# Will this change to a Trainium2 kernel pass its check?

The kernel runs 3 model parts in a row (bertb, ebf, cerebras) on the 8 cores of one Trainium2 chip. It is written with Tile and Bass and kept as a source tree under src/, which a build step joins into one file. The check builds it, runs it in the instruction-level simulator with the race detector on, and compares the outputs with a reference. The source before the change passes.

## The change

~~~diff
--- a/src/bertb/attention.py
+++ b/src/bertb/attention.py
@@ -1,35 +1,118 @@
 from src.bertb.config import HD, QT, TOKENS
 from src.common import constants
-from src.common.arena import BankRing
 from src.common.linear import cuts
-from src.common.softmax import exp_rows, transpose_probs, weighted_rows
-from src.common.types import ALU, BF16, PARTS
-def emit(p, cols, part):
-    qT, kA, kB, qB = (p.get("bertb." + k) for k in ("qT", "kA", "kB", "qB"))
-    mix, stage, half = p.new("bertb.mix_" + part.name), p.new("bertb.stage_" + part.name), part.half
-    rings = dict(s=BankRing(p.arena, [0, 3], "s"), t=BankRing(p.arena, [6], "pt"), o=BankRing(p.arena, [7], "o"))
+from src.common.types import ALU, AF, AX, BF16, F32, PARTS
+NEAR = 8
+class Unit:
+    def __init__(self, part, head, tile):
+        self.part, self.head, self.tile = part, head, tile
+        self.outs = [tile, tile + part.half] if head else [tile]
+        self.stage = None if head else tile
+def units(part, lo=0, hi=None):
+    out = []
     for t in range(part.tiles):
-        if t < half:
-            at = (part.at + t) * PARTS
-            unit(p, rings, qB[:, at : at + PARTS], kB, 64, [mix[:, j, 64:] for j in (t, t + half)])
-        at = part.lo + t * PARTS
-        unit(p, rings, qT[:, at : at + PARTS], kA, 0, [mix[:, t, :64]])
-        to_stage(p, cols, rings["o"], mix[:, t, :], stage[:, t * PARTS : (t + 1) * PARTS], constants.EVEN_LOW if t < half else constants.ODD_LOW)
-def unit(p, rings, q, k, at, outs):
-    v = p.get("bertb.v")
-    s = rings["s"].next([1536])
-    for lo, hi in cuts(TOKENS):
-        p.pe.matmul(s[:, lo:hi], lhsT=q, rhs=k[:, lo:hi], start=True, stop=True)
-    probs, pT = p.new("bertb.p"), p.new("bertb.pT")
-    inv = exp_rows(p, probs[:], s[:, :TOKENS], PARTS)
-    for lo, hi, engine in ((0, 4, "dve"), (4, 10, "act")):
-        transpose_probs(p, rings["t"], probs, pT[:, lo:hi, :], PARTS, PARTS, range(lo, hi), engine)
-    o = rings["o"].next([HD])
-    weighted_rows(p, o[:], lambda i: pT[:, i, :], lambda i: v[:, i, at : at + HD], QT)
-    for out in outs:
-        p.dve.tensor_scalar(out=out, in0=o[:], scalar1=inv, scalar2=None, op0=ALU.mult)
-def to_stage(p, cols, ring, mix, out, keep):
-    ps = ring.next([PARTS], BF16)
-    p.pe.transpose(ps[:], mix, p.get("ident")[:])
-    p.dve.tensor_scalar(out=out, in0=ps[:], scalar1=cols.col(p, "v"), scalar2=constants.mask(p, keep), op0=ALU.add, op1=ALU.mult)
+        out += [Unit(part, 1, t)] if t < part.half else []
+        out.append(Unit(part, 0, t))
+    return out[lo:hi]
+class Pipeline:
+    def __init__(self, p, s, cols, todo):
+        self.p, self.s, self.cols, self.todo, self.n = p, s, cols, todo, len(todo)
+        self.q = (p.get("bertb.qT"), p.get("bertb.qB"))
+        self.k, self.v = (p.get("bertb.kA"), p.get("bertb.kB")), p.get("bertb.v")
+        self.sets = [p.arena.banks(3 * i, [1536], name="scores") for i in range(2)]
+        self.near = p.arena.banks(6, [NEAR, PARTS], BF16, name="near")
+        self.last = p.arena.banks(7, [8, PARTS], BF16, name="last")
+        self.far, self.out, self.flat = self.last[:, 0:2, :], self.last[:, 4, :].bitcast(F32), self.last[:, 6, :]
+        self.probs = [p.new("bertb.p") for _ in range(3)]
+        self.pT = [p.new("bertb.pT") for _ in range(2)]
+        self.stats = p.new("bertb.stats")
+        self.scored, self.topped, self.exped, self.turned, self.copied, self.mixed, self.put = ({} for _ in range(7))
+        self.flipped, self.staged = {}, {}
+    def tiles(self):
+        own = [self.near, self.last, self.stats, *self.sets, *self.probs, *self.pT, *self.q, *self.k, self.v]
+        return [t[:] for t in own + [self.p.get(key) for key in ("ident", "masks", "bertb.cols")]]
+    def stat(self, u, i):
+        return self.stats[:, 3 * (u % 4) + i : 3 * (u % 4) + i + 1]
+    def scores(self, u):
+        p, s, unit = self.p, self.s, self.todo[u]
+        at = (unit.part.at + unit.tile) * PARTS if unit.head else unit.part.lo + unit.tile * PARTS
+        s.wait("pe", self.exped.get(u - 2))
+        for lo, hi in cuts(TOKENS):
+            inst = p.pe.matmul(self.sets[u % 2][:, lo:hi], lhsT=self.q[unit.head][:, at : at + PARTS], rhs=self.k[unit.head][:, lo:hi], start=True, stop=True)
+        self.scored[u] = s.post("pe", inst)
+    def top(self, u):
+        self.s.wait("dve", self.scored[u])
+        inst = self.p.dve.tensor_reduce(out=self.stat(u, 0), in_=self.sets[u % 2][:, :TOKENS], axis=AX.X, op=ALU.max, negate=True)
+        self.topped[u] = self.s.post("dve", inst)
+    def exp(self, u):
+        self.s.wait("act", self.topped[u], self.turned.get(u - 3))
+        inst = self.p.act.activation(self.probs[u % 3][:], self.sets[u % 2][:, :TOKENS], AF.Exp, bias=self.stat(u, 0), scale=1.0, accum_out=self.stat(u, 1))
+        self.exped[u] = self.s.post("act", inst)
+    def turn(self, u):
+        p, s = self.p, self.s
+        s.wait("pe", self.exped[u], self.copied.get((u - 1, "dve")), self.put.get(u - 2), self.staged.get(u - 3))
+        for i in range(NEAR, QT):
+            inst = p.pe.transpose(self.far[:, i - NEAR, :], self.probs[u % 3][:, i * PARTS : (i + 1) * PARTS], p.get("ident")[:])
+        far = s.post("pe", inst)
+        s.wait("pe", self.copied.get((u - 1, "act")))
+        for i in range(NEAR):
+            inst = p.pe.transpose(self.near[:, i, :], self.probs[u % 3][:, i * PARTS : (i + 1) * PARTS], p.get("ident")[:])
+        self.turned[u] = s.post("pe", inst)
+        self.turned[u, "far"] = far
+    def copy_near(self, u):
+        self.s.wait("act", self.turned[u], self.mixed.get(u - 2))
+        inst = self.p.act.copy(self.pT[u % 2][:, :NEAR, :], self.near[:])
+        self.copied[u, "act"] = self.s.post("act", inst)
+    def copy_far(self, u):
+        self.s.wait("dve", self.turned[u, "far"], self.mixed.get(u - 1), self.flipped.get(u - 2))
+        inst = self.p.dve.tensor_copy(self.pT[u % 2][:, NEAR:, :], self.far)
+        self.copied[u, "dve"] = self.s.post("dve", inst)
+    def mix(self, u):
+        p, s, lo = self.p, self.s, HD * self.todo[u].head
+        s.wait("pe", self.copied[u, "act"], self.copied[u, "dve"], self.put.get(u - 1), self.staged.get(u - 2))
+        for i in range(QT):
+            inst = p.pe.matmul(self.out, lhsT=self.pT[u % 2][:, i, :], rhs=self.v[:, i, lo : lo + HD], start=i == 0, stop=i == QT - 1)
+        self.mixed[u] = s.post("pe", inst)
+    def divide(self, u):
+        p, s, unit = self.p, self.s, self.todo[u]
+        mix, lo = p.get("bertb.mix_" + unit.part.name), HD * unit.head
+        s.wait("dve", self.exped[u])
+        inv = s.post("dve", p.dve.reciprocal(self.stat(u, 2), self.stat(u, 1)))
+        s.wait("dve", self.mixed[u], inv, self.flipped.get(u - 1))
+        for t in unit.outs:
+            inst = p.dve.tensor_scalar(out=mix[:, t, lo : lo + HD], in0=self.out, scalar1=self.stat(u, 2), scalar2=None, op0=ALU.mult)
+        self.put[u] = s.post("dve", inst)
+    def flip(self, u):
+        p, s, unit = self.p, self.s, self.todo[u]
+        if unit.stage is None:
+            return
+        s.wait("pe", self.put[u], self.staged.get(u - 1))
+        inst = p.pe.transpose(self.flat, p.get("bertb.mix_" + unit.part.name)[:, unit.stage, :], p.get("ident")[:])
+        self.flipped[u] = s.post("pe", inst)
+    def stage(self, u):
+        p, s, unit = self.p, self.s, self.todo[u]
+        if unit.stage is None:
+            return
+        stage, t = p.get("bertb.stage_" + unit.part.name), unit.stage
+        keep = constants.mask(p, constants.EVEN_LOW if t < unit.part.half else constants.ODD_LOW)
+        s.wait("dve", self.flipped[u], self.mixed.get(u + 1))
+        inst = p.dve.tensor_scalar(out=stage[:, t * PARTS : (t + 1) * PARTS], in0=self.flat, scalar1=self.cols.col(p, "v"), scalar2=keep, op0=ALU.add, op1=ALU.mult)
+        self.staged[u] = s.post("dve", inst)
+    def run(self):
+        steps = ((self.scores, 2), (self.copy_near, -1), (self.copy_far, -1), (self.divide, -2), (self.stage, -3),
+                 (self.turn, 0), (self.mix, -1), (self.flip, -2), (self.exp, 1), (self.top, 2))
+        for step in range(-2, self.n + 3):
+            for do, ahead in steps:
+                if 0 <= step + ahead < self.n:
+                    do(step + ahead)
+def emit(p, cols, lanes, todo, name):
+    with lanes.section(name) as s:
+        pipe = Pipeline(p, s, cols, todo)
+        pipe.run()
+        s.finish(pipe.tiles(), s.last())
+        for part in {u.part.name for u in todo}:
+            mine = [u for u in range(len(todo)) if todo[u].part.name == part]
+            marks = [m for u in mine for m in (pipe.staged.get(u), pipe.put[u])]
+            last = max(m for m in marks if m is not None)
+            s.finish([p.get(f"bertb.{key}_{part}")[:] for key in ("mix", "stage")], [last])
 
--- a/src/bertb/plan.py
+++ b/src/bertb/plan.py
@@ -49,7 +49,8 @@
         add(name, [TOKENS], "b.load", "b.mix")
     add("qB", [TOKENS // 2], "b.qkv", "b.mix")
     add("v", [QT, 128], "b.qkv", "b.mix")
-    add("p", [TOKENS], "b.attn", "b.mix", slots=2)
+    add("p", [TOKENS], "b.attn", "b.mix", slots=3)
+    add("stats", [12], "b.attn", "b.mix", F32)
     add("pT", [QT, 128], "b.attn", "b.mix", slots=2)
     add("gain", [D], "b.qkv", "b.head")
     add("bias", [D], "b.qkv", "b.head")
--- a/src/schedule.py
+++ b/src/schedule.py
@@ -16,6 +16,7 @@
 from src.cerebras import tables as cerebras_tables
 from src.common import constants
 from src.common.arena import Arena, BankRing, Buf
+from src.common.lanes import Lanes
 from src.common.program import Program
 from src.common.stream import SLOTS, Stream
 from src.common.types import BF16
@@ -78,14 +79,17 @@
     bertb_load.transpose(p, narrow)
     cols.turn(p, 7)
     bertb_qkv.emit(p, cols, narrow)
-    r = bertb_mix.open_round(p)
+    r, lanes = bertb_mix.open_round(p), Lanes(p, "bertb")
     all_cols[1].turn(p, 7)
     all_cols[2].turn(p, 7)
     ebf_front.clear_queries(p)
     ebf_front.diagonals(p, all_cols[1])
-    bertb_attention.emit(p, cols, MAIN)
+    for part in (MAIN, HEAD):
+        p.new("bertb.mix_" + part.name)
+        p.new("bertb.stage_" + part.name)
+    todo = bertb_attention.units(MAIN) + bertb_attention.units(HEAD)
+    bertb_attention.emit(p, cols, lanes, todo, "attention")
     bertb_mix.send(p, r, MAIN)
-    bertb_attention.emit(p, cols, HEAD)
     bertb_mix.send(p, r, HEAD)
     r.close()
     bertb_qkv.spread_norm_rows(p, bank, narrow)
~~~

## Review

The change rewrites src/bertb/attention.py as a hand-ordered pipeline over a Lanes section with explicit post and wait marks, and the changed src/schedule.py imports src/common/lanes.py. The first question is what section, post, wait, last and finish do in that file, and how many semaphores and increments they use.

~~~text
$ cat -n src/common/lanes.py | sed -n '1,38p'
1	class Lanes:
2	    def __init__(self, p, name, engines=("pe", "dve", "act")):
3	        self.p = p
4	        self.sems = {e: p.tc.alloc_semaphore(f"{name}_{e}") for e in engines}
5	        self.handles = {"pe": p.pe, "dve": p.dve, "act": p.act, "pool": p.pool, "sp": p.sp}
6	    def section(self, name):
7	        return Section(self, name)
8	class Section:
9	    def __init__(self, lanes, name):
10	        self.lanes, self.count, self.seen, self.done = lanes, dict.fromkeys(lanes.sems, 0), {}, {}
11	        self.guard = lanes.p.tc.tile_critical(name=name, done=self.done)
12	    def __enter__(self):
13	        self.marker = self.guard.__enter__()
14	        return self
15	    def __exit__(self, *args):
16	        if args[0] is None:
17	            for e, n in self.count.items():
18	                if n:
19	                    self.done.setdefault((self.lanes.sems[e], n), [])
20	        return self.guard.__exit__(*args)
21	    def post(self, engine, inst):
22	        self.count[engine] += 1
23	        inst.then_inc(self.lanes.sems[engine], 1)
24	        return engine, self.count[engine]
25	    def wait(self, engine, *marks):
26	        need = {}
27	        for mark in marks:
28	            if mark is not None:
29	                need[mark[0]] = max(need.get(mark[0], 0), mark[1])
30	        for e, n in need.items():
31	            if self.seen.get((engine, e), 0) < n:
32	                self.seen[engine, e] = n
33	                self.lanes.handles[engine].wait_ge(self.lanes.sems[e], n)
34	    def last(self):
35	        return [(e, n) for e, n in self.count.items() if n]
36	    def finish(self, tiles, marks):
37	        for e, n in marks:
38	            self.done.setdefault((self.lanes.sems[e], n), []).extend(tiles)
~~~

Lanes holds one semaphore per engine, counts increments per section, skips a wait that the same engine already met, and hands a done table to tile_critical. The next question is what src/schedule.py runs ahead of the attention phase.

~~~text
$ cat -n src/schedule.py | sed -n '1,80p'
1	from src.bertb import attention as bertb_attention
2	from src.bertb import ffn as bertb_ffn
3	from src.bertb import load as bertb_load
4	from src.bertb import mix as bertb_mix
5	from src.bertb import out as bertb_out
6	from src.bertb import plan as bertb_plan
7	from src.bertb import qkv as bertb_qkv
8	from src.bertb.config import HEAD, MAIN
9	from src.cerebras import attention as cerebras_attention
10	from src.cerebras import ffn as cerebras_ffn
11	from src.cerebras import front as cerebras_front
12	from src.cerebras import mix as cerebras_mix
13	from src.cerebras import out as cerebras_out
14	from src.cerebras import plan as cerebras_plan
15	from src.cerebras import qkv as cerebras_qkv
16	from src.cerebras import tables as cerebras_tables
17	from src.common import constants
18	from src.common.arena import Arena, BankRing, Buf
19	from src.common.program import Program
20	from src.common.stream import SLOTS, Stream
21	from src.common.types import BF16
22	from src.ebf import attention as ebf_attention
23	from src.ebf import front as ebf_front
24	from src.ebf import gate as ebf_gate
25	from src.ebf import kv as ebf_kv
26	from src.ebf import merge as ebf_merge
27	from src.ebf import mlp as ebf_mlp
28	from src.ebf import out as ebf_out
29	from src.ebf import plan as ebf_plan
30	STAGES = ["b.load", "b.qkv", "b.attn", "b.mix", "b.ffn", "e.front", "e.kv", "e.gate", "e.attn", "e.merge", "e.mlp"]
31	STAGES += ["c.front", "c.qkv", "c.attn", "c.mix", "c.ffn", "b.head", "c.out"]
32	def hand_over():
33	    return [
34	        Buf("y0.main", [768], BF16, "b.ffn", "e.merge", parts=96),
35	        Buf("y0.head", [768], BF16, "c.front", "b.head", parts=64),
36	        Buf("y1.own", [768], BF16, "e.mlp", "c.front", parts=96),
37	    ]
38	def all_loads():
39	    heads, wo, ffn = cerebras_plan.loads()
40	    again = bertb_plan.loads("h")
41	    return bertb_plan.loads() + ebf_plan.loads() + again[:2] + heads + again[2:6] + wo + again[6:] + ffn
42	def run(tc, ins, outs):
43	    cols = [bertb_plan.columns(), ebf_plan.columns(), cerebras_plan.columns()]
44	    banks = [bertb_plan.row_bank(), ebf_plan.row_bank(), cerebras_plan.row_bank()]
45	    bufs = constants.bufs(STAGES[0], STAGES[-1]) + Stream.bufs(STAGES[0], STAGES[-1]) + hand_over()
46	    bufs += bertb_plan.bufs() + ebf_plan.bufs() + cerebras_plan.bufs()
47	    for x in (*cols, *banks):
48	        bufs += x.bufs()
49	    arena = Arena(tc, STAGES, bufs)
50	    with tc.sbuf_pool(name="small", bufs=6) as small, tc.sbuf_pool(name="arena", bufs=1) as sbuf, tc.psum_pool(name="banks", bufs=1) as psum:
51	        arena.open(sbuf, psum)
52	        p = Program(tc, ins, outs, arena)
53	        p.small = small
54	        stream = Stream(p, all_loads())
55	        narrow, wide = BankRing(arena, [0, 1, 2, 3], "n"), BankRing(arena, [4, 6], "w")
56	        layers(p, stream, cols, banks, narrow, wide)
57	def layers(p, stream, cols, banks, narrow, wide):
58	    load(p, stream, cols, banks)
59	    bertb(p, stream, cols[0], banks[0], cols, narrow, wide)
60	    ebf(p, stream, cols[1], banks[1], narrow, wide)
61	    cerebras(p, stream, cols, banks, narrow, wide)
62	def load(p, stream, cols, banks):
63	    bertb_load.inputs(p)
64	    p.read_index()
65	    bertb_load.projections(p)
66	    constants.emit(p)
67	    cols[0].load(p, p.sp)
68	    constants.load_masks(p)
69	    bertb_qkv.clear(p)
70	    for b in banks:
71	        b.emit(p, p.pool)
72	    cols[1].load(p, p.pool)
73	    stream.start(4)
74	    cols[2].load(p, p.sp)
75	    bertb_load.residuals(p)
76	    stream.start(SLOTS - 4)
77	def bertb(p, stream, cols, bank, all_cols, narrow, wide):
78	    bertb_load.transpose(p, narrow)
79	    cols.turn(p, 7)
80	    bertb_qkv.emit(p, cols, narrow)
~~~

The lanes.py lines left open how the library reads the done table. This grep asks which pages in docs describe critical sections and the done table.

~~~text
$ grep -rnE 'tile_critical|done=|critical section' docs
(library or docs, not printed)
~~~

The changed code places banks with arena.banks at fixed indexes and tiles with p.new. The question is how src/common/arena.py places banks, dtypes and slots, and how ring indexes advance.

~~~text
$ cat -n src/common/arena.py | sed -n '1,64p'
1	from src.common.types import BANK, F32, PARTS, width
2	SBUF_BYTES = 192 * 1024 - 512
3	class Buf:
4	    def __init__(self, key, free, dtype, first, last, parts=PARTS, slots=1, at=None):
5	        self.key, self.free, self.dtype, self.parts, self.slots, self.at = key, list(free), dtype, parts, slots, at
6	        self.first, self.last = first, last
7	        size = width(dtype)
8	        for n in free:
9	            size *= n
10	        self.slot_bytes = -(-size // 32) * 32
11	        self.bytes = self.slot_bytes * slots
12	class Arena:
13	    def __init__(self, tc, stages, bufs):
14	        self.tc, self.order = tc, {name: i for i, name in enumerate(stages)}
15	        self.bufs, self.turn, self.live = {}, {}, {}
16	        for b in bufs:
17	            assert b.key not in self.bufs, b.key
18	            self.bufs[b.key] = b
19	        self._place()
20	    def _life(self, b):
21	        return self.order[b.first], self.order[b.last]
22	    def _place(self):
23	        placed = [b for b in self.bufs.values() if b.at is not None]
24	        todo = [b for b in self.bufs.values() if b.at is None]
25	        span = lambda b: self._life(b)[1] - self._life(b)[0] + 1
26	        for b in sorted(todo, key=lambda b: (-span(b) // 6, -b.bytes)):
27	            s, e = self._life(b)
28	            assert s <= e, b.key
29	            taken = sorted((o.at, o.at + o.bytes) for o in placed if self._life(o)[0] <= e and s <= self._life(o)[1])
30	            at = 0
31	            for lo, hi in taken:
32	                if at + b.bytes <= lo:
33	                    break
34	                at = max(at, hi)
35	            assert at + b.bytes <= SBUF_BYTES, f"no room for {b.key}: {at + b.bytes} of {SBUF_BYTES}\n{self.table()}"
36	            b.at = at
37	            placed.append(b)
38	    def table(self):
39	        rows = sorted((b for b in self.bufs.values() if b.at is not None), key=lambda b: (self._life(b)[0], b.at))
40	        return "\n".join(f"{b.key:24s} {b.at:7d} +{b.bytes:6d} {b.first}..{b.last}" for b in rows)
41	    def open(self, sbuf, psum):
42	        self.sbuf, self.psum = sbuf, psum
43	    def new(self, key):
44	        b = self.bufs[key]
45	        turn = self.turn[key] = (self.turn.get(key, -1) + 1) % b.slots
46	        name = key.replace(".", "_")
47	        t = self.sbuf.tile([b.parts, *b.free], b.dtype, name=f"{name}_{turn}", offset=b.at + turn * b.slot_bytes)
48	        self.live[key] = t
49	        return t
50	    def get(self, key):
51	        return self.live[key]
52	    def banks(self, bank, free, dtype=F32, parts=PARTS, name="ps"):
53	        size = width(dtype)
54	        for n in free:
55	            size *= n
56	        assert bank * BANK + size <= 8 * BANK, (name, bank, free)
57	        return self.psum.tile([parts, *free], dtype, name=f"{name}_b{bank}", offset=bank * BANK)
58	class BankRing:
59	    def __init__(self, arena, banks, name):
60	        self.arena, self.list, self.name, self.n = arena, list(banks), name, 0
61	    def next(self, free, dtype=F32, parts=PARTS):
62	        bank = self.list[self.n % len(self.list)]
63	        self.n += 1
64	        return self.arena.banks(bank, free, dtype, parts, f"{self.name}{len(free)}")
~~~

The arena lines put scores at banks 0 and 3, near at bank 6 and last at bank 7. The docs grep pointed to programming-models/02-tile.md lines 118 to 160. The question is how entry and done accesses are ordered.

~~~text
$ cat -n docs/trainium-docs/programming-models/02-tile.md | sed -n '116,172p'
(library or docs, not printed)
~~~

With done= given, the Tile page leaves the order inside the body to the kernel, has Tile hold a body instruction behind prior use of its tensors, and keeps later code that depends on how the body used a listed tile back until the listed values are reached. The arena lines show slots rotating by p.new and get returning the live tile. The question is what src/bertb/plan.py holds for the lifetimes, slots and dtypes of p, pT, mix and stage.

~~~text
$ cat -n src/bertb/plan.py | sed -n '1,64p'
1	import concourse.bass as bass
2	from src.bertb.config import D, FC, HEAD, KC, MAIN, QT, TOKENS
3	from src.common.arena import Buf
4	from src.common.columns import Columns, whole
5	from src.common.rowbank import RowBank
6	from src.common.stream import Load, cols_source, rows_source
7	from src.common.types import BF16, F32
8	def pair_row(name):
9	    def source(p):
10	        v = p.ins[name]
11	        own = v[bass.ds(p.pid * 64, 64)].rearrange("(c f) -> c f", c=1)
12	        shared = v[bass.ds(p.pair * 64 + 512, 64)].rearrange("(c f) -> c f", c=1)
13	        return [(slice(0, 64), own), (slice(64, 128), shared)]
14	    return source
15	def columns():
16	    cols = Columns("bertb", "b.load", "b.load", "b.head")
17	    for name in ("q", "k", "v"):
18	        cols.add(name, 1, pair_row(f"bertb_b_{name}"))
19	    cols.add("g_a", KC, whole("bertb_g_a"))
20	    cols.add("b_a", KC, whole("bertb_b_a"))
21	    cols.add("b_up", FC, whole("bertb_b_up"))
22	    return cols
23	def row_bank():
24	    bank = RowBank("bertb.bias_rows", D, "b.load", "b.head")
25	    for name in ("b_o", "b_down", "g_m", "b_m"):
26	        bank.add(name, "bertb_" + name, 0, D)
27	    return bank
28	def wo_source(half):
29	    def source(p):
30	        src, r0 = p.ins["bertb_w_o"], 4 * half
31	        out = [((slice(0, 64), slice(None), slice(None)), src[r0 * 64 : (r0 + 4) * 64, :].rearrange("(r d) n -> d r n", d=64))]
32	        shared = src[512 + r0 * 32 : 512 + r0 * 32 + 128, :].rearrange("(r d) n -> d r n", d=64)
33	        return out + [((slice(64, 128), slice(odd, 4, 2), slice(None)), shared) for odd in range(2)]
34	    return source
35	def loads(tag=""):
36	    out = [Load(f"bertb.wo{i}{tag}", [4, D], wo_source(i)) for i in range(2)]
37	    out += [Load(f"bertb.up{i}{tag}", [KC, D], cols_source("bertb_w_up", i * D, D)) for i in range(4)]
38	    out += [Load(f"bertb.down{i}{tag}", [KC, D], rows_source("bertb_w_down", i * KC, KC)) for i in range(4)]
39	    return out
40	def bufs():
41	    b = []
42	    def add(key, free, first, last, dtype=BF16, **kw):
43	        b.append(Buf("bertb." + key, free, dtype, first, last, **kw))
44	    add("x", [QT, D], "b.load", "b.load")
45	    add("xT", [KC, TOKENS], "b.load", "b.qkv")
46	    for name in ("wq", "wk", "wv"):
47	        add(name, [KC, 128], "b.load", "b.qkv")
48	    for name in ("qT", "kA", "kB"):
49	        add(name, [TOKENS], "b.load", "b.mix")
50	    add("qB", [TOKENS // 2], "b.qkv", "b.mix")
51	    add("v", [QT, 128], "b.qkv", "b.mix")
52	    add("p", [TOKENS], "b.attn", "b.mix", slots=2)
53	    add("pT", [QT, 128], "b.attn", "b.mix", slots=2)
54	    add("gain", [D], "b.qkv", "b.head")
55	    add("bias", [D], "b.qkv", "b.head")
56	    for part, late, end in ((MAIN, "b.mix", "b.ffn"), (HEAD, "c.front", "b.head")):
57	        name = part.name
58	        add("mix_" + name, [part.tiles, 128], "b.attn", "b.mix")
59	        add("stage_" + name, [part.tiles * 128], "b.attn", "b.mix")
60	        add("mixT_" + name, [8, part.rows], "b.mix", end)
61	        add("x_" + name, [D], "b.load", end, parts=part.rows)
62	        for key, free, dtype in (("z_", [D], BF16), ("hT_", [KC, part.rows], BF16), ("hid_", [FC, part.rows], BF16), ("t_", [D], F32)):
63	            add(key + name, free, late, end, dtype, parts=part.rows if key in ("z_", "t_") else 128)
64	    return b
~~~

The changed tiles method fetches the key bertb.cols, and stage reads cols.col. The question is which keys src/common/columns.py creates.

~~~text
$ cat -n src/common/columns.py | sed -n '1,42p'
1	from src.common.arena import Buf
2	from src.common.types import BF16, F32, PARTS
3	class Columns:
4	    def __init__(self, key, first, ready, last):
5	        self.key, self.first, self.ready, self.last, self.at, self.loads, self.n = key, first, ready, last, {}, [], 0
6	    def add(self, name, chunks, source):
7	        if self.n % PARTS + chunks > PARTS:
8	            self.n += PARTS - self.n % PARTS
9	        self.at[name] = self.n
10	        self.loads.append((self.n, chunks, source))
11	        self.n += chunks
12	    def blocks(self):
13	        return -(-self.n // PARTS)
14	    def bufs(self):
15	        return [
16	            Buf(self.key + ".rows", [self.blocks(), PARTS], BF16, self.first, self.ready),
17	            Buf(self.key + ".cols", [self.blocks(), PARTS], F32, self.first, self.last),
18	        ]
19	    def load(self, p, queue):
20	        rows = p.new(self.key + ".rows")
21	        p.pool.memset(rows[:], 0.0)
22	        for at, chunks, source in self.loads:
23	            lo = at % PARTS
24	            for part, src in source(p):
25	                dst = rows[lo : lo + chunks, at // PARTS, part] if part else rows[lo : lo + chunks, at // PARTS, :]
26	                queue.dma_start(out=dst, in_=src)
27	    def turn(self, p, bank):
28	        rows, cols = p.get(self.key + ".rows"), p.new(self.key + ".cols")
29	        for b in range(self.blocks()):
30	            ps = p.arena.banks(bank, [PARTS], BF16, name="cols")
31	            p.pe.transpose(ps[:], rows[:, b, :], p.get("ident")[:])
32	            p.dve.tensor_copy(cols[:, b, :], ps[:])
33	    def col(self, p, name, chunk=0, lo=0, hi=PARTS):
34	        at = self.at[name] + chunk
35	        return p.get(self.key + ".cols")[lo:hi, at // PARTS, at % PARTS : at % PARTS + 1]
36	    def cols(self, p, name, chunks):
37	        at = self.at[name]
38	        return p.get(self.key + ".cols")[:, at // PARTS, at % PARTS : at % PARTS + chunks]
39	def whole(name):
40	    return lambda p: [(None, p.ins[name][:].rearrange("(c f) -> c f", f=PARTS))]
41	def matrix(name):
42	    return lambda p: [(None, p.ins[name][:, :].rearrange("j (c f) -> (j c) f", f=PARTS))]
~~~

Columns creates bertb.cols. The unit list and pipeline depend on the part fields at, lo, half and tiles. The question is what values HD, QT, TOKENS, MAIN and HEAD have in src/bertb/config.py.

~~~text
$ cat -n src/bertb/config.py | sed -n '1,12p'
1	TOKENS, D, HEADS, HD, FF = 1280, 768, 12, 64, 3072
2	KC, FC = D // 128, FF // 128
3	SPLIT = 512
4	QT = TOKENS // 128
5	SCALE = 0.125
6	class Part:
7	    def __init__(self, name, tile, tiles, rows, at):
8	        self.name, self.tile, self.tiles, self.rows, self.at = name, tile, tiles, rows, at
9	        self.half = tiles // 2
10	        self.lo, self.hi = tile * 128, (tile + tiles) * 128
11	MAIN = Part("main", 4, 6, 96, 0)
12	HEAD = Part("head", 0, 4, 64, 3)
~~~

config.py gives nine MAIN and six HEAD units from six and four tiles with halves. The arena refuses a buffer that it places without a set at and that ends past SBUF_BYTES, and src/bertb/plan.py adds a slot of p and stats from b.attn to b.mix. The question is which ebf buffers live in those stages.

~~~text
$ cat -n src/ebf/plan.py | sed -n '1,78p'
1	import concourse.bass as bass
2	from src.common.arena import Buf
3	from src.common.columns import Columns, matrix, whole
4	from src.common.rowbank import RowBank
5	from src.common.stream import Load, cols_source, rows_source
6	from src.common.types import BF16, F32
7	from src.ebf.config import COLS, D, FC, FF, HALO, HEADS, KC, MERGE_TAPS, NEAR, OWN, SPAN, TAPS, TOKENS
8	def columns():
9	    cols = Columns("ebf", "b.load", "b.qkv", "e.mlp")
10	    cols.add("taps", TAPS * FC, matrix("ebf_taps"))
11	    cols.add("merge_taps", MERGE_TAPS * FC, matrix("ebf_merge_taps"))
12	    for name, chunks in (("g_a", KC), ("b_a", KC), ("g_g", KC), ("b_g", KC), ("b_q", KC), ("b_k", KC), ("b_o", KC),
13	                         ("b_in", 2 * FC), ("g_s", FC), ("b_s", FC), ("b_out", KC), ("g_m", KC), ("b_m", KC), ("b_mup", FC)):
14	        cols.add(name, chunks, whole("ebf_" + name))
15	    return cols
16	def row_bank():
17	    bank = RowBank("ebf.bias_rows", D, "b.load", "e.mlp")
18	    for name in ("b_v", "b_merge", "b_mdown"):
19	        bank.add(name, "ebf_" + name, 0, D)
20	    for i in range(2):
21	        bank.add(f"b_in{i}", "ebf_b_in", FF + i * D, D)
22	    return bank
23	def loads():
24	    out = [Load("ebf." + key, [KC, D], rows_source("ebf_w_" + key[1], 0, KC)) for key in ("wk", "wv", "wq")]
25	    out += [Load(f"ebf.in{i}", [KC, D], cols_source("ebf_w_in", i * D, D)) for i in (2, 3, 0, 1)]
26	    out += [Load(f"ebf.out{i}", [KC, D], rows_source("ebf_w_out", i * KC, KC)) for i in range(2)]
27	    out += [Load(f"ebf.pos{i}", [HEADS // 2, TOKENS], position_source(i), parts=COLS) for i in range(2)]
28	    out += [Load("ebf.wo", [KC, D], rows_source("ebf_w_o", 0, KC))]
29	    out += [Load(f"ebf.merge{i}", [KC, D], rows_source("ebf_w_merge", i * KC, KC)) for i in range(2)]
30	    out += [Load(f"ebf.mup{i}", [KC, D], cols_source("ebf_w_mup", i * D, D)) for i in range(2)]
31	    return out + [Load(f"ebf.mdown{i}", [KC, D], rows_source("ebf_w_mdown", i * KC, KC)) for i in range(2)]
32	def position_source(half):
33	    def source(p):
34	        src, n, pid = p.ins["ebf_pos_bias"][:, :], HEADS // 2, p.pid
35	        view = lambda step, rows: bass.AP(tensor=src.tensor, offset=half * n * SPAN, ap=[[step, rows], [SPAN, n], [1, SPAN - step * (rows - 1)]])
36	        not_first, is_last = (p.nc.s_assert_within(x >> 3, 0, 1) for x in (pid + 7, pid + 1))
37	        before = p.nc.s_assert_within(not_first + (7 - pid) * OWN + (TOKENS - 1 - 7 * OWN), 0, TOKENS - 1)
38	        after = p.nc.s_assert_within(is_last + (7 - pid) * OWN - 1, 0, TOKENS - 1)
39	        rows = lambda lo, hi: (slice(lo, hi), slice(None), slice(None))
40	        out = [(rows(HALO, HALO + OWN), view(1, OWN)[:, :, bass.ds((7 - pid) * OWN, TOKENS)])]
41	        out.append((rows(0, HALO), view(0, HALO)[:, :, bass.ds(after, TOKENS)]))
42	        return out + [(rows(HALO + OWN, COLS), view(0, HALO)[:, :, bass.ds(before, TOKENS)])]
43	    return source
44	def bufs():
45	    b = []
46	    def add(key, free, first, last, dtype=BF16, **kw):
47	        b.append(Buf("ebf." + key, free, dtype, first, last, **kw))
48	    add("diag", [TAPS * FC, 128], "b.mix", "e.gate")
49	    add("merge_diag", [MERGE_TAPS * FC, 128], "b.mix", "e.merge")
50	    add("z", [D], "e.front", "e.mlp", parts=OWN, slots=2)
51	    add("ends", [2, KC, HALO], "e.front", "e.front")
52	    add("edges", [8, 2 * KC * HALO], "e.front", "e.kv")
53	    add("pick", [2, KC * HALO, 8], "e.kv", "e.kv", F32)
54	    add("halo", [2, KC * HALO], "e.kv", "e.kv", F32)
55	    add("hA", [KC, COLS], "e.front", "e.gate")
56	    add("hG", [KC, COLS], "e.front", "e.gate")
57	    add("k_own", [KC, OWN], "e.kv", "e.kv")
58	    add("v_own", [D], "e.kv", "e.kv", parts=OWN)
59	    add("k_all", [8, KC * OWN], "e.front", "e.attn")
60	    add("v_all", [8, D], "e.front", "e.attn", parts=OWN)
61	    add("qE", [KC, COLS], "e.front", "e.attn")
62	    add("qO", [KC, COLS], "e.front", "e.attn")
63	    add("gate", [FC, COLS], "e.gate", "e.gate")
64	    add("both", [FF], "e.gate", "e.gate", parts=COLS)
65	    add("z_both", [FF], "e.gate", "e.gate", parts=COLS)
66	    add("u", [FC, COLS], "e.gate", "e.gate")
67	    add("gated", [FC, NEAR], "e.gate", "e.gate")
68	    add("pair", [FC, NEAR], "e.gate", "e.merge")
69	    add("s", [TOKENS], "e.attn", "e.attn", F32, parts=COLS, slots=2)
70	    add("p", [TOKENS], "e.attn", "e.attn", parts=COLS, slots=2)
71	    add("pT", [8, COLS], "e.attn", "e.attn", parts=OWN, slots=2)
72	    add("mix", [D], "e.attn", "e.merge", parts=COLS)
73	    add("mixT", [KC, COLS], "e.merge", "e.merge")
74	    add("merged", [FC, OWN], "e.merge", "e.merge")
75	    add("x3", [D], "e.merge", "e.mlp", F32, parts=OWN)
76	    add("hM", [KC, OWN], "e.mlp", "e.mlp")
77	    add("hid", [FC, OWN], "e.mlp", "e.mlp")
78	    return b
~~~

The ebf plan places qE and qO from e.front on, and diag and merge_diag from b.mix on, while schedule.py calls clear_queries and diagonals ahead of bertb attention. The question is which buffers those two functions create and write.

~~~text
$ cat -n src/ebf/front.py | sed -n '1,37p'
1	from src.common import constants, norm
2	from src.common.linear import transpose_halves
3	from src.common.types import ALU, AX, CORES, PARTS
4	from src.ebf.config import COLS, D, FC, HALO, KC, MERGE_TAPS, OWN, TAPS
5	def own(p, r, cols, ring):
6	    hA, hG, z, ends = p.new("ebf.hA"), p.new("ebf.hG"), p.new("ebf.z"), p.new("ebf.ends")
7	    norm.normal_rows(p, z, p.get("y0.main"), OWN)
8	    zT = transpose_halves(p, ring, z, OWN, KC)
9	    for engine, c, x in zT:
10	        put = p.dve.tensor_copy if engine == "dve" else p.act.copy
11	        for side, lo in ((0, 0), (1, OWN - HALO)):
12	            put(ends[:, side, c, :], x[:, lo : lo + HALO])
13	    r.gather(ends[:].rearrange("p s c t -> p (s c t)"))
14	    spread(p, cols, zT, lambda h, c: h[:, c, HALO : HALO + OWN], hA, hG)
15	def halo(p, cols):
16	    edges, halo = p.get("ebf.edges")[:].rearrange("p r (s f) -> p s f r", s=2), p.new("ebf.halo")
17	    pick = p.new("ebf.pick")
18	    for side, column in ((0, constants.BEFORE), (1, constants.AFTER)):
19	        one = constants.mask(p, column, n=CORES).unsqueeze(1).to_broadcast([PARTS, KC * HALO, CORES])
20	        p.dve.tensor_tensor(out=pick[:, side], in0=edges[:, 1 - side], in1=one, op=ALU.mult)
21	        p.dve.tensor_reduce(out=halo[:, side, :], in_=pick[:, side], axis=AX.X, op=ALU.add)
22	    place = lambda h, c: h[:].rearrange("p c (g f) -> p c g f", f=HALO)[:, c, 0::25, :]
23	    zT = [("dve" if c < 3 else "act", c, halo[:].rearrange("p s (c f) -> p c s f", f=HALO)[:, c]) for c in range(KC)]
24	    spread(p, cols, zT, place, p.get("ebf.hA"), p.get("ebf.hG"))
25	def spread(p, cols, zT, place, hA, hG):
26	    for h, name in ((hA, "a"), (hG, "g")):
27	        for engine, c, x in zT:
28	            norm.affine(p, place(h, c), x, cols.col(p, "g_" + name, c), cols.col(p, "b_" + name, c), engine)
29	def diagonals(p, cols):
30	    for key, name, n in (("ebf.diag", "taps", TAPS * FC), ("ebf.merge_diag", "merge_taps", MERGE_TAPS * FC)):
31	        out = p.new(key)
32	        ident = p.get("ident")[:].unsqueeze(1).to_broadcast([PARTS, n, PARTS])
33	        taps = cols.cols(p, name, n).unsqueeze(2).to_broadcast([PARTS, n, PARTS])
34	        p.pool.tensor_tensor(out=out[:], in0=ident, in1=taps, op=ALU.mult)
35	def clear_queries(p):
36	    p.pool.memset(p.new("ebf.qE")[64:], 0.0)
37	    p.pool.memset(p.new("ebf.qO")[:64], 0.0)
~~~

The placement needs OWN, COLS, FC, KC, TAPS and MERGE_TAPS of ebf and the widths of types. This grep asks for the constants in src/ebf/config.py, to be set beside the bertb values.

~~~text
$ grep -rnE '^[A-Z].* = ' src
src/ebf/config.py:1:TOKENS, D, HEADS, HD, FF = 768, 768, 12, 64, 1536
src/ebf/config.py:2:KC, FC = D // 128, FF // 128
src/ebf/config.py:3:OWN, HALO = 96, 4
src/ebf/config.py:4:COLS = OWN + 2 * HALO
src/ebf/config.py:5:NEAR = OWN + 2
src/ebf/config.py:6:SPAN = 2 * TOKENS - 1
src/ebf/config.py:7:SCALE = 0.125
src/ebf/config.py:8:TAPS, MERGE_TAPS = 7, 3
src/ebf/attention.py:5:HALF = TOKENS // 2
src/schedule.py:30:STAGES = ["b.load", "b.qkv", "b.attn", "b.mix", "b.ffn", "e.front", "e.kv", "e.gate", "e.attn", "e.merge", "e.mlp"]
src/common/arena.py:2:SBUF_BYTES = 192 * 1024 - 512
src/common/stream.py:4:SLOT = 9216
src/common/stream.py:5:SLOTS = 11
src/common/stream.py:6:UNDER_WAY = 3
src/common/rowbank.py:3:LANES = 4
src/common/constants.py:6:EVEN, ODD, LEFT, RIGHT, EVEN_LOW, ODD_LOW, BEFORE, AFTER, WIDTH = 0, 1, 2, 3, 4, 5, 8, 16, 24
src/common/exchange.py:2:GROUP = [list(range(CORES))]
src/common/types.py:2:BF16 = mybir.dt.bfloat16
src/common/types.py:3:F32 = mybir.dt.float32
src/common/types.py:4:AF = mybir.ActivationFunctionType
src/common/types.py:5:ALU = mybir.AluOpType
src/common/types.py:6:AX = mybir.AxisListType
src/common/types.py:7:PARTS = 128
src/common/types.py:8:CORES = 8
src/common/types.py:9:BANK = 2048
src/common/types.py:10:EPS = 1e-05
src/cerebras/config.py:1:TOKENS, D, HEADS, HD, FF = 256, 1536, 12, 128, 6144
src/cerebras/config.py:2:KC = D // 128
src/cerebras/config.py:3:OWN, BLOCKS, SPAN = 32, 4, 384
src/cerebras/config.py:4:FF_OWN = FF // 8
src/cerebras/config.py:5:FC = FF_OWN // 128
src/cerebras/config.py:6:QT = TOKENS // 128
src/cerebras/config.py:7:SCALE = 0.088388348
src/cerebras/config.py:8:MASKED = -1e30
src/build.py:13:SRC = Path(__file__).resolve().parent
src/build.py:14:NAME = (SRC / "NAME").read_text().strip()
src/build.py:15:FUNCS = (ast.FunctionDef, ast.AsyncFunctionDef, ast.Lambda)
src/build.py:16:COMPS = (ast.ListComp, ast.SetComp, ast.DictComp, ast.GeneratorExp)
src/build.py:155:LOADED = {}
src/bertb/config.py:1:TOKENS, D, HEADS, HD, FF = 1280, 768, 12, 64, 3072
(46 lines in all)
~~~

front.py shows qE and qO created before attention although their life starts at e.front; with p at 7680 bytes, qE works out to offset 91200 and stats to 88448 past the ring, under 94720. The pipeline shares bank 7 among far, out and flat and relies on program order within one engine. This grep asks what the docs state about PSUM bank reads during PE writes.

~~~text
$ grep -rnE 'race detector|same engine|same bank|in program order|PSUM bank|accum_out' docs/trainium-docs
(library or docs, not printed)
~~~

The PSUM page, 02-psum.md, counts a PE write and a DVE or ACT access at once on one bank and one 32-partition quadrant as a collision. Whether allocation in a section body meets a refusal remains unanswered, and activation's returned object and src/build.py's joining stay unread. Does the changed kernel pass?

## Verdict

1. The change leaves the order inside bertb attention to the kernel, with one Lanes section and explicit marks; p gets three slots, stats is new.
2. Marks: each mark used through get is posted at an earlier step or earlier in the same step of run, so no wait is lost and the trace order can run without deadlock.
3. Reuse: scores(u) waits exped(u-2); exp(u) waits turned(u-3); copy_near(u) waits mixed(u-2); copy_far(u) waits mixed(u-1); stat slot u%4 is first rewritten by top(u), which DVE runs after divide(u-4). The inv wait covers the reciprocal.
4. Bank 7, the heaviest risk: 02-psum.md line 11 makes a PE write and a DVE read at once on one bank and quadrant an error. turn waits copied(u-1), put(u-2), staged(u-3); mix waits copied(u), put(u-1), staged(u-2); flip waits put(u). copy_far, divide and stage wait the preceding PE work. This risk is closed.
5. Memory: arena.py lines 22 to 37 put p at 46720 to 54400 past the ring, stats at 88448 and the early qE and qO at 91200 to 93696, below 94720. No overlap, no overflow.
6. Completion: lanes.py lines 34 to 38 list tiles at final counts; mix and stage finish after the last staged mark, which follows flipped.
7. Open: allocation inside a section, the instruction activation returns, and src/build.py; likely harmless. Verdict: passes.

Forecast: passes.

## The check

~~~text
tile_stack_bertb_ebf_cerebras.py: 41 modules, 1448 lines
Relative error of output 0 in the simulator: 3.565e-03
Relative error of output 1 in the simulator: 5.368e-03
Relative error of output 2 in the simulator: 5.931e-03
1 passed
~~~

## What the pass rests on

The run passed with relative errors of 3.565e-03, 5.368e-03 and 5.931e-03, so the forecast held. In the diff, scores reuses a score set behind exped(u-2), while turn(u-2) waits on it only later in the step. Which lines of attention.py use exped or topped?

~~~text
$ grep -rnE 'exped|topped|turned|sets\[|steps = |self\.flip, -2' src/bertb/attention.py
29:        self.scored, self.topped, self.exped, self.turned, self.copied, self.mixed, self.put = ({} for _ in range(7))
39:        s.wait("pe", self.exped.get(u - 2))
41:            inst = p.pe.matmul(self.sets[u % 2][:, lo:hi], lhsT=self.q[unit.head][:, at : at + PARTS], rhs=self.k[unit.head][:, lo:hi], start=True, stop=True)
45:        inst = self.p.dve.tensor_reduce(out=self.stat(u, 0), in_=self.sets[u % 2][:, :TOKENS], axis=AX.X, op=ALU.max, negate=True)
46:        self.topped[u] = self.s.post("dve", inst)
48:        self.s.wait("act", self.topped[u], self.turned.get(u - 3))
49:        inst = self.p.act.activation(self.probs[u % 3][:], self.sets[u % 2][:, :TOKENS], AF.Exp, bias=self.stat(u, 0), scale=1.0, accum_out=self.stat(u, 1))
50:        self.exped[u] = self.s.post("act", inst)
53:        s.wait("pe", self.exped[u], self.copied.get((u - 1, "dve")), self.put.get(u - 2), self.staged.get(u - 3))
60:        self.turned[u] = s.post("pe", inst)
61:        self.turned[u, "far"] = far
63:        self.s.wait("act", self.turned[u], self.mixed.get(u - 2))
67:        self.s.wait("dve", self.turned[u, "far"], self.mixed.get(u - 1), self.flipped.get(u - 2))
79:        s.wait("dve", self.exped[u])
102:        steps = ((self.scores, 2), (self.copy_near, -1), (self.copy_far, -1), (self.divide, -2), (self.stage, -3),
103:                 (self.turn, 0), (self.mix, -1), (self.flip, -2), (self.exp, 1), (self.top, 2))
~~~

The grep answered: line 39 makes PE wait for exped(u-2) before scores(u) overwrites the set, while line 53 waits later, in turn. Lines 102 and 103 put scores(u) ahead of turn(u-2) in one step. Is line 39 the wait that the score sets depend on?

Line 39 guards the two PSUM score sets: scores(u) on PE overwrites set u%2, which the exp of unit u-2 on ACT reads at line 49 and the top of unit u-2 on DVE reads at line 45. In run, scores(2) comes ahead of turn(0), so the PE wait at line 53 comes too late. Without line 39 the matmuls of unit 2 may start while top(0) and exp(0) have yet to read set 0. The race detector should report a data race on the first score set.

~~~diff
--- a/src/bertb/attention.py
+++ b/src/bertb/attention.py
@@ -36,7 +36,7 @@
     def scores(self, u):
         p, s, unit = self.p, self.s, self.todo[u]
         at = (unit.part.at + unit.tile) * PARTS if unit.head else unit.part.lo + unit.tile * PARTS
-        s.wait("pe", self.exped.get(u - 2))
+        s.wait("pe", None)
         for lo, hi in cuts(TOKENS):
             inst = p.pe.matmul(self.sets[u % 2][:, lo:hi], lhsT=self.q[unit.head][:, at : at + PARTS], rhs=self.k[unit.head][:, lo:hi], start=True, stop=True)
         self.scored[u] = s.post("pe", inst)
~~~

A data race is likely: the build should succeed, and the race detector should stop the run with a RaceCondition between a PE matmul of line 41 writing a score set and a read of it at line 45 or 49.

~~~text
tile_stack_bertb_ebf_cerebras.py: 41 modules, 1448 lines
E   concourse.bass_interp.WorkerRaceCondition: Worker process crashed during simulation: 1 (exit code 1), 2 (exit code 1), 3 (exit code 1), 4 (exit code 1), 5 (exit code 1), 6 (exit code 1), 7 (exit code 1), 8 (exit code 1)
E   Worker 1 raised bass_rust.PsumBankConflict: PSUM bank conflict (core 0): DVE READ(scores_b0_510) and the earlier PE WRITE(scores_b0_510) both use PSUM bank 0, partitions 0-31, and nothing orders them: the earlier instruction is PE instruction #327 and engine DVE is only synchronized with PE instructions through #323. Two engines may not access one 2048-byte PSUM bank within the same 32-partition quadrant at the same time, reads included and whether or not their bytes overlap (here partitions 0-127 on PE and 0-127 on DVE): the bank is one single-ported RAM per partition and the hardware does not arbitrate. On trn2 the NEFF runs to completion and NRT reports TRAINIUM_NC_ERROR_TYPE_PSUM_COLLISION (NRT_EXEC_COMPLETED_WITH_ERR, code 1004), a colliding read can return corrupted data and a colliding Activation or DVE write is mostly dropped; measured for every pairing of a PE write, an Activation read or write and a DVE read or write in one block, clean across quadrants and across banks. Order the two with a semaphore wait, or put them on different banks. (neuron-cc's scheduler fences s
E   Prior Instruction I-532 :  PE Matmult out=[dt.float32@scores_b0_510_set:[[1536, 128], [1, 512]]] in=[dt.bfloat16@bertb_kB_0_161_set:[[1280, 128], [1, 512]], dt.bfloat16@bertb_qB_0_475_set+128:[[640, 128], [1, 128]]] start_tensor_calc=True stop_tensor_calc=True tile_size=(128, 128) tile_position=(0, 0)  layer=timed_kernel
E   Current Instruction I-524 : DVE TensorReduce wait:S[Activation_88]>=8 out=[dt.float32@bertb_stats_0_519_set:[[12, 128], [1, 1]]] in=[dt.float32@scores_b0_510_set:[[1536, 128], [1, 1280]]] op=AluOpType.max axis=AxisListType.X negate=True  update:S[bertb_dve]++1 layer=timed_kernel
E   Prior WRITE AP: PhysicalAccessPattern(ap=[[1536, 128], [1, 512]], offset=0, dtype=dt.float32, dynamic_ap_info=None, memref='scores_b0_510', memsetref='scores_b0_510_set', shape_register=None, bass_ap=None)
E   Current READ AP: PhysicalAccessPattern(ap=[[1536, 128], [1, 1280]], offset=0, dtype=dt.float32, dynamic_ap_info=None, memref='scores_b0_510', memsetref='scores_b0_510_set', shape_register=None, bass_ap=None)
E   Prior Instruction Traceback:
E     File "test_sim_stack_bertb_ebf_cerebras.py", line 1161, in test_tile_stack_bertb_ebf_cerebras
E       _rtest()
E     File "test_sim_stack_bertb_ebf_cerebras.py", line 867, in test_tile_stack_bertb_ebf_cerebras
E       _ret = tile_stack_bertb_ebf_cerebras_kernel(tc, ins, outs)
E     File "src/main.py:5, in tile_stack_bertb_ebf_cerebras_kernel
E       schedule__run(tc, ins, outs)
E     File "src/schedule.py:57, in schedule__run
E       schedule__layers(p, stream, cols, banks, narrow, wide)
E     File "src/schedule.py:60, in schedule__layers
E       schedule__bertb(p, stream, cols[0], banks[0], cols, narrow, wide)
E     File "src/schedule.py:91, in schedule__bertb
E       bertb_attention__emit(p, cols, lanes, todo, "attention")
E     File "src/bertb/attention.py:111, in bertb_attention__emit
E       pipe.run()
E     File "src/bertb/attention.py:107, in run
E       do(step + ahead)
E     File "src/bertb/attention.py:41, in scores
E       inst = p.pe.matmul(self.sets[u % 2][:, lo:hi], lhsT=self.q[unit.head][:, at : at + common_types__PARTS], rhs=self.k[unit.head][:, lo:hi], start=True, stop=True)
E   Current Instruction Traceback:
E     File "test_sim_stack_bertb_ebf_cerebras.py", line 1161, in test_tile_stack_bertb_ebf_cerebras
E       _rtest()
E     File "test_sim_stack_bertb_ebf_cerebras.py", line 867, in test_tile_stack_bertb_ebf_cerebras
E       _ret = tile_stack_bertb_ebf_cerebras_kernel(tc, ins, outs)
E     File "src/main.py:5, in tile_stack_bertb_ebf_cerebras_kernel
E       schedule__run(tc, ins, outs)
E     File "src/schedule.py:57, in schedule__run
E       schedule__layers(p, stream, cols, banks, narrow, wide)
E     File "src/schedule.py:60, in schedule__layers
E       schedule__bertb(p, stream, cols[0], banks[0], cols, narrow, wide)
E     File "src/schedule.py:91, in schedule__bertb
E       bertb_attention__emit(p, cols, lanes, todo, "attention")
E     File "src/bertb/attention.py:111, in bertb_attention__emit
E       pipe.run()
...
E       do(step + ahead)
E     File "src/bertb/attention.py:45, in top
E       inst = self.p.dve.tensor_reduce(out=self.stat(u, 0), in_=self.sets[u % 2][:, :bertb_config__TOKENS], axis=common_types__AX.X, op=common_types__ALU.max, negate=True)
E   (The other workers' errors are in this exception's `raised`, and on stderr.)
1 failed
~~~

## Why

In src/bertb/attention.py, line 39 holds the PE matmuls of scores(u) behind exped(u-2), a count on semaphore bertb_act, before they overwrite score set u%2. The exp posts that mark at line 50 after waiting for topped(u-2), so both earlier reads of the set come first. With line 39's wait removed the run failed: the DVE read of line 45 and the PE write of line 41, both on scores_b0, had nothing ordering them. The printed message shows the DVE read; the ACT read at line 49, the bank 7 waits and the buffer offsets are not isolated.

The try slipped in the kind of error: it foretold a data race, while Worker 1 raised PsumBankConflict, whose message disregards byte overlap.

In these runs, score sets reused inside the hand-ordered section held with the overwrite waiting behind the earlier reads, and failed once that wait was removed.

Read before the verdict: src/common/lanes.py:1-38, src/schedule.py:1-80, src/common/arena.py:1-64, docs/trainium-docs/programming-models/02-tile.md:116-172, src/bertb/plan.py:1-64, src/common/columns.py:1-42, src/bertb/config.py:1-12, src/ebf/plan.py:1-78, src/ebf/front.py:1-37.
